# Will this change to a Trainium2 kernel pass its check?

The kernel runs 3 model parts in a row (unet, mamba780, pythia1b) on the 8 cores of one Trainium2 chip. It is written with Tile and Bass and kept as a source tree under src/, which a build step joins into one file. The check builds it, runs it in the instruction-level simulator with the race detector on, and compares the outputs with a reference. The source before the change passes.

## The change

~~~diff
--- a/src/mamba/conv.py
+++ b/src/mamba/conv.py
@@ -1,16 +1,17 @@
 from src.common.kernel import ACT, ALU
 TAPS = (3, 4, 0, 1, 2)
 LEFT = 8
+PLACE = (1, 2, 0, 3, 4)
 def pad(k):
     k.dve.memset(k.sb["uS"][:, :, 0:LEFT], 0.0).then_inc(k.sem("mc.dv"), 1)
 def scale(k, x):
     v = k.dve
     v.wait_ge(k.sem("mn.dv"), 2)
-    v.wait_ge(k.sem("mj.pe"), 2 + x)
+    v.wait_ge(k.sem("mj.pe"), 2 + PLACE[x])
     v.tensor_tensor(k.sb["uS"][:, x, LEFT : LEFT + 384], k.ps[1 + x][:, 0:384], k.sb["Rb"][:], ALU.mult).then_inc(k.sem("mc.dv"), 1)
 def taps(k, x):
     pe, s = k.pe, k.sb
-    pe.wait_ge(k.sem("mc.dv"), 2 + x)
+    pe.wait_ge(k.sem("mc.dv"), 2 + PLACE[x])
     for j in range(4):
         at = LEFT - 3 + j
         mm = pe.matmul(k.ps[1 + x][:, 0:384], s["dg"][:, 4 * TAPS[x] + j], s["uS"][:, x, at : at + 384], start=(j == 0), stop=(j == 3))
--- a/src/mamba/decay.py
+++ b/src/mamba/decay.py
@@ -21,6 +21,10 @@
     v.wait_ge(dv, 3)
     na = s["na"][:].unsqueeze(1).to_broadcast([128, 3, 6])
     v.scalar_tensor_tensor(blocks(s["da"][:]), blocks(s["dt"][:]), -1.0, na, ALU.mult, ALU.mult).then_inc(dv, 1)
+    v.wait_ge(dv, 4)
+    v.tensor_copy(s["dah"][:], s["da"][:]).then_inc(dv, 1)
+    v.wait_ge(dv, 5)
+    v.tensor_tensor(s["dal"][:], s["da"][:], s["dah"][:], ALU.subtract).then_inc(dv, 1)
 def cumulate(k, bank):
     s, pe, v, a, dv, ac = k.sb, k.pe, k.dve, k.act, k.sem("md.dv"), k.sem("md.ac")
     pe.wait_ge(dv, 4)
@@ -29,28 +33,28 @@
     v.wait_ge(k.sem("md.pe"), 1)
     v.tensor_scalar(s["nrl"][:], bank[:, 0:18], -1.0, None, ALU.mult).then_inc(dv, 1)
     v.tensor_copy(s["tot"][:], bank[:, 18:36]).then_inc(dv, 1)
-    v.wait_ge(dv, 6)
+    v.wait_ge(dv, 8)
     v.tensor_tensor(s["de"][:], s["tot"][:], s["nrl"][:], ALU.add).then_inc(dv, 1)
-    a.wait_ge(dv, 7)
+    a.wait_ge(dv, 9)
     a.activation(s["er"][:], s["nrl"][:], ACT.Exp, scale=-1.0).then_inc(ac, 1)
     a.activation(s["de"][:], s["de"][:], ACT.Exp).then_inc(ac, 1)
     a.activation(s["et"][:], s["tot"][:], ACT.Exp).then_inc(ac, 1)
-def fades(k, ring):
+def fades(k, g, bank):
     s, pe, a, fp, fa = k.sb, k.pe, k.act, k.sem("mf.pe"), k.sem("mf.ac")
-    for g in range(5):
-        n = 4 if g < 4 else 2
-        bank = ring[g % 2]
-        if g == 0:
-            pe.wait_ge(k.sem("md.dv"), 7)
-        elif g >= 2:
-            pe.wait_ge(fa, 4 * (g - 1))
-        pe.matmul(bank[:, 0 : 128 * n], s["eye_bf"][:], s["mask4"][:, 0 : 128 * n], start=True, stop=False)
-        for i in range(n):
-            q = 4 * g + i
-            mm = pe.matmul(bank[:, 128 * i : 128 * i + 128], s["da"][:, q : q + 1].to_broadcast([128, 128]), s["tri"][:], start=False, stop=(i == n - 1))
-        mm.then_inc(fp, 1)
-        a.wait_ge(fp, g + 1)
-        for i in range(n):
-            q = 4 * g + i
-            a.activation(s["E"][:, q], bank[:, 128 * i : 128 * i + 128], ACT.Exp, bias=s["nrl"][:, q : q + 1]).then_inc(fa, 1)
+    n = 4 if g < 4 else 2
+    if g == 0:
+        pe.wait_ge(k.sem("md.dv"), 9)
+    elif g >= 2:
+        pe.wait_ge(fa, 4 * (g - 1))
+    pe.matmul(bank[:, 0 : 128 * n], s["eye_bf"][:], s["mask4"][:, 0 : 128 * n], start=True, stop=False)
+    for i in range(n):
+        q = 4 * g + i
+        for term in ("dah", "dal"):
+            mm = pe.matmul(bank[:, 128 * i : 128 * i + 128], s[term][:, q : q + 1].to_broadcast([128, 128]), s["tri_bf"][:], start=False,
+                           stop=(i == n - 1 and term == "dal"))
+    mm.then_inc(fp, 1)
+    a.wait_ge(fp, g + 1)
+    for i in range(n):
+        q = 4 * g + i
+        a.activation(s["E"][:, q], bank[:, 128 * i : 128 * i + 128], ACT.Exp, bias=s["nrl"][:, q : q + 1]).then_inc(fa, 1)
 
--- a/src/mamba/gate.py
+++ b/src/mamba/gate.py
@@ -5,7 +5,7 @@
     k.act.activation(k.sb["sz"][:, c], bank[:, 0:MINE], ACT.Silu, scale=k.sb["rst"][:, c : c + 1]).then_inc(k.sem("mg.ac"), 1)
 def gate(k, c, bank):
     s, v, a = k.sb, k.dve, k.act
-    v.wait_ge(k.sem("ms.pe"), 8 - c)
+    v.wait_ge(k.sem("ms.pe"), 10 - 2 * c)
     v.wait_ge(k.sem("mg.ac"), 3 - c)
     y = bank[:, 0:MINE]
     if c:
@@ -26,17 +26,19 @@
         mm = pe.transpose(b[:, 128 * m : 128 * m + 128], s["mg"][:, c, 128 * m : 128 * m + 128], s["eye_bf"][:])
     mm.then_inc(k.sem("mg.pe"), 1)
     v.wait_ge(k.sem("mg.pe"), n)
-    for lo, hi in ((104, 128), (0, 104)) if c == 2 else ((0, 128),):
-        gain = s["gcol"][:, 14:17].unsqueeze(2).to_broadcast([128, 3, hi - lo])
-        src = b[:, 0:384].rearrange("p (m t) -> p m t", m=3)[:, :, lo:hi]
-        v.tensor_tensor(s["gT"][:, :, 128 * c + lo : 128 * c + hi], src, gain, ALU.mult).then_inc(k.sem("mg.t"), 1)
+    src = b[:, 0:384].rearrange("p (m t) -> p m t", m=3)
+    gain = s["gcol"][:, 14:17].unsqueeze(2)
+    if c == 2:
+        v.tensor_tensor(s["gT24"][:], src[:, :, 104:128], gain.to_broadcast([128, 3, 24]), ALU.mult).then_inc(k.sem("mg.t"), 1)
+    v.tensor_tensor(s["gT"][:, :, 128 * c : 128 * c + 128], src, gain.to_broadcast([128, 3, 128]), ALU.mult).then_inc(k.sem("mg.t"), 1)
 def send24(k):
     s, p = k.sb, k.pool
     how = dict(remote_sem=k.sem("mg.r24"), local_sem=k.sem("mg.l"))
     p.wait_ge(k.sem("mg.sq"), 1)
     p.remote_dma_broadcast_einops(s["ssg24"][:].unsqueeze(2), s["ssq"][104:128, 2:3], repeat="R p i -> S p R i", **how)
     p.wait_ge(k.sem("mg.t"), 1)
-    p.remote_dma_broadcast_einops(s["G24"][:], s["gT"][:, :, 360:384], repeat="R p m t -> S p (R m) t", **how)
+    dst = s["G24"][:].rearrange("p (r m) t -> p r (m t)", r=8)
+    p.remote_dma_broadcast_einops(dst, s["gT24"][:].rearrange("p m t -> p (m t)"), repeat="R p f -> S p R f", **how)
 def send(k):
     s, p = k.sb, k.pool
     how = dict(remote_sem=k.sem("mg.r"), local_sem=k.sem("mg.l"))
--- a/src/mamba/norm.py
+++ b/src/mamba/norm.py
@@ -2,17 +2,15 @@
 from src.common.kernel import ACT, ALU
 from src.mamba.config import CH, CHUNKS, EPS
 GATHER = 4
-SPLIT = (("mn.sqp", range(0, 2)), ("mn.sqd", range(2, 6)), ("mn.sqa", range(6, 10)))
+SPLIT = (("mn.sqd", range(0, 6)), ("mn.sqa", range(6, 10)))
 def squares(k):
     y, sq = k.sb["yT"], k.sb["sq"]
-    for eng in (k.pool, k.dve, k.act):
+    for eng in (k.dve, k.act):
         for piece, value in (("A", 48), ("F", 96), ("B", 48)):
             eng.wait_ge(arrival(k, GATHER, piece), value)
     for ch in SPLIT[0][1]:
-        k.pool.tensor_tensor(sq[:, ch], y[:, ch], y[:, ch], ALU.mult).then_inc(k.sem("mn.sqp"), 1)
+        k.dve.tensor_tensor(sq[:, ch], y[:, ch], y[:, ch], ALU.mult).then_inc(k.sem("mn.sqd"), 1)
     for ch in SPLIT[1][1]:
-        k.dve.tensor_tensor(sq[:, ch], y[:, ch], y[:, ch], ALU.mult).then_inc(k.sem("mn.sqd"), 1)
-    for ch in SPLIT[2][1]:
         k.act.activation(sq[:, ch], y[:, ch], ACT.Square).then_inc(k.sem("mn.sqa"), 1)
 def sums(k, bank):
     s, pe, v, tp, dv = k.sb, k.pe, k.dve, k.sem("mn.pe"), k.sem("mn.dv")
--- a/src/mamba/plan.py
+++ b/src/mamba/plan.py
@@ -6,6 +6,7 @@
 KC = CHUNKS + EXTRA
 PLAN = pack("CONST", 4096, [("tri", (P, 128), F32), ("ones_f", (P, 128), F32), ("mask4", (P, 512), BF), ("mask_f", (P, 512), F32)])
 PLAN += pack("MW", 0, [("win", (P, KC, WIDTH), BF)])
+PLAN += pack("CONST", 1632, [("tri_bf", (P, 128), BF), ("dah", (P, 18), BF), ("dal", (P, 18), BF)])
 PLAN += pack("MO", 0, [("wom", (P, 24, OUT), BF)])
 PLAN += pack("UG", 0, [("G", (P, 24, 384), BF)])
 PLAN += pack("UA", 6400, [
@@ -16,7 +17,7 @@
     ("link", (P, 384), BF), ("put2", (P, 2, 128), BF), ("y1a", (P, 3, OUT_A), BF), ("y1b", (P, 3, OUT_B), BF), ("xb", (P, 3, OUT_B), BF),
     ("G24", (P, 24, 24), BF), ("ssg24", (24, 8), F32), ("y24", (24, OUT), BF), ("x24", (24, OUT), BF)])
 PLAN += pack("MA", 0, [("sq", (P, CHUNKS, 384), BF)])
-PLAN += pack("MA", 0, [("sz", (P, 3, MINE), BF), ("mg", (P, 3, MINE), BF), ("gT", (P, 3, 384), BF), ("sqj", (P, MINE), BF)])
+PLAN += pack("MA", 0, [("sz", (P, 3, MINE), BF), ("mg", (P, 3, MINE), BF), ("gT", (P, 3, 384), BF), ("gT24", (P, 3, 24), BF), ("sqj", (P, MINE), BF)])
 PLAN += pack("MA", 7680, [("Rb", (P, 384), F32), ("uS", (P, 5, 392), BF), ("valT", (P, 3, 384), BF), ("putT", (P, 384), BF), ("getT", (P, 384), BF)])
 PLAN += pack("MA", 16992, [
     ("dg", (P, 20, 128), BF), ("dskip", (P, 3, 128), BF), ("mvrow", (17, 128), BF), ("trow", (4, 640), BF), ("brow3", (1, 18), BF),
--- a/src/mamba/prep.py
+++ b/src/mamba/prep.py
@@ -41,6 +41,7 @@
     v.memset(s["wcol"][:, 0:1], 2.0)
     v.memset(s["wcol"][0:96, 1:2], 2.0)
     v.memset(s["wcol"][0:16, 8:10], 2.0)
+    v.tensor_copy(s["tri_bf"][:], s["tri"][:])
     v.tensor_copy(s["sel"][:], s["selx"][:]).then_inc(dv, 1)
 def diagonals(k):
     s, v = k.sb, k.dve
--- a/src/mamba/ssd.py
+++ b/src/mamba/ssd.py
@@ -4,10 +4,24 @@
     return ap.rearrange("p (h e) -> p h e", h=HEADS)
 def over(col, c, n):
     return col[:, HEADS * c : HEADS * c + HEADS].unsqueeze(2).to_broadcast([128, HEADS, n])
+def link(k, bank):
+    s, pe, a, v = k.sb, k.pe, k.act, k.dve
+    pe.wait_ge(k.sem("mc.ac"), 2)
+    for c in range(3):
+        t = slice(128 * c, 128 * c + 128)
+        mm = pe.matmul(bank[:, t], s["putT"][:, t], s["getT"][:, t])
+    mm.then_inc(k.sem("ms.pe"), 1)
+    a.wait_ge(k.sem("ms.pe"), 1)
+    a.copy(s["link"][:], bank[:, 0:384]).then_inc(k.sem("ms.ac"), 1)
+    v.wait_ge(k.sem("ms.ac"), 1)
+    for c in range(3):
+        v.wait_ge(k.sem("mf.ac"), 6 * c + 6)
+        e = s["E"][:, 6 * c : 6 * c + 6]
+        v.tensor_tensor(e, e, s["link"][:, 128 * c : 128 * c + 128].unsqueeze(1).to_broadcast([128, HEADS, 128]), ALU.mult).then_inc(k.sem("ms.dv"), 1)
 def turn(k):
-    s, pe, sp, ac = k.sb, k.pe, k.sem("ms.pe"), k.sem("mc.ac")
+    s, pe, sp = k.sb, k.pe, k.sem("ms.pe")
     b4, b5, eye = k.ps[4][:].bitcast(BF), k.ps[5][:].bitcast(BF), s["eye_bf"]
-    pe.wait_ge(ac, 5)
+    pe.wait_ge(k.sem("mc.ac"), 5)
     for c in range(3):
         for m in range(3):
             dst = (b4[:, 512 * c : 512 * c + 384] if c < 2 else b5[:, 0:384])[:, 128 * m : 128 * m + 128]
@@ -17,36 +31,23 @@
     for c in range(2):
         mm = pe.transpose(b5[:, 512 + 128 * c : 640 + 128 * c], s["putT"][:, 128 * c : 128 * c + 128], eye[:])
     mm.then_inc(sp, 1)
-    for c in range(3):
-        t = slice(128 * c, 128 * c + 128)
-        mm = pe.matmul(k.ps[3][:, t], s["putT"][:, t], s["getT"][:, t])
-    mm.then_inc(sp, 1)
 def values(k):
-    s, v, a, sp, dv, ac = k.sb, k.dve, k.act, k.sem("ms.pe"), k.sem("ms.dv"), k.sem("ms.ac")
+    s, v, a, sp, dv = k.sb, k.dve, k.act, k.sem("ms.pe"), k.sem("ms.dv")
     b4, b5 = k.ps[4][:].bitcast(BF), k.ps[5][:].bitcast(BF)
-    v.wait_ge(k.sem("md.dv"), 3)
-    for c in range(3):
-        v.wait_ge(sp, 1 if c < 2 else 2)
-        src = b4[:, 512 * c : 512 * c + 384] if c < 2 else b5[:, 0:384]
-        v.tensor_tensor(heads(s["vald"][:, c]), heads(src), over(s["dt"], c, HEAD), ALU.mult).then_inc(dv, 1)
+    a.wait_ge(sp, 3)
+    a.copy(s["put2"][:].rearrange("p c n -> p (c n)"), b5[:, 512:768]).then_inc(k.sem("ms.ac"), 1)
+    v.wait_ge(sp, 2)
+    for c in range(2):
+        v.tensor_tensor(heads(s["vald"][:, c]), heads(b4[:, 512 * c : 512 * c + 384]), over(s["dt"], c, HEAD), ALU.mult).then_inc(dv, 1)
     v.wait_ge(k.sem("md.ac"), 7)
     for c in range(2):
-        v.wait_ge(dv, c + 1)
+        v.wait_ge(dv, 4 + c)
         v.tensor_tensor(heads(s["vald2"][:, c]), heads(s["vald"][:, c]), over(s["de"], c, HEAD), ALU.mult).then_inc(dv, 1)
-    a.wait_ge(sp, 3)
-    a.copy(s["link"][:], k.ps[3][:, 0:384]).then_inc(ac, 1)
-    a.wait_ge(dv, 3)
-    a.copy(s["put2"][:].rearrange("p c n -> p (c n)"), b5[:, 512:768]).then_inc(ac, 1)
-def mask(k, c):
-    s, v = k.sb, k.dve
-    v.wait_ge(k.sem("mf.ac"), 6 * c + 6)
-    v.wait_ge(k.sem("ms.ac"), 1)
-    e = s["E"][:, 6 * c : 6 * c + 6]
-    link = s["link"][:, 128 * c : 128 * c + 128].unsqueeze(1).to_broadcast([128, HEADS, 128])
-    v.tensor_tensor(e, e, link, ALU.mult).then_inc(k.sem("ms.dv"), 1)
+    v.wait_ge(k.sem("ms.ac"), 2)
+    v.tensor_tensor(heads(s["vald"][:, 2]), heads(b5[:, 0:384]), over(s["dt"], 2, HEAD), ALU.mult).then_inc(dv, 1)
 def states(k, bank1, bank2):
     s, pe, v, sp, dv = k.sb, k.pe, k.dve, k.sem("ms.pe"), k.sem("ms.dv")
-    pe.wait_ge(dv, 5)
+    pe.wait_ge(dv, 7)
     pe.wait_ge(k.sem("ms.ac"), 2)
     for c, bank in enumerate((bank1, bank2)):
         pe.matmul(bank[:, 0:MINE], s["put2"][:, c], s["vald2"][:, c]).then_inc(sp, 1)
@@ -58,17 +59,20 @@
     v.tensor_tensor(s["S2"][:], s["Rb"][:], bank2[:, 0:MINE], ALU.add).then_inc(dv, 1)
 def inside(k, c, bank):
     s, pe = k.sb, k.pe
-    pe.wait_ge(k.sem("ms.dv"), 8 - c)
+    pe.wait_ge(k.sem("ms.dv"), 8)
     for m in range(3):
         pe.matmul(bank[:, 128 * m : 128 * m + 128], s["valT"][:, m, 128 * c : 128 * c + 128], s["dskip"][:, m], start=(m == 0), stop=False, skip_group_check=True)
     for h in range(HEADS):
         mm = pe.matmul(bank[:, HEAD * h : HEAD * h + HEAD], s["E"][:, 6 * c + h], s["vald"][:, c, HEAD * h : HEAD * h + HEAD],
                        start=False, stop=(h == HEADS - 1), skip_group_check=True)
     mm.then_inc(k.sem("ms.pe"), 1)
+def carried_pe(k, c, bank):
+    k.pe.wait_ge(k.sem("ms.dv"), 11)
+    k.pe.matmul(bank[:, 0:MINE], k.sb["getT"][:, 128 * c : 128 * c + 128], k.sb["S2" if c == 2 else "S1"][:]).then_inc(k.sem("ms.pe"), 1)
+def carried_dve(k, c, bank):
+    k.dve.wait_ge(k.sem("ms.pe"), 11 - 2 * c)
+    k.dve.tensor_tensor(heads(k.sb["ysum"][:, c - 1]), heads(bank[:, 0:MINE]), over(k.sb["er"], c, HEAD), ALU.mult).then_inc(k.sem("ms.dv"), 1)
 def carried(k, c, bank):
-    s, pe, v, n = k.sb, k.pe, k.dve, 3 - c
-    pe.wait_ge(k.sem("ms.dv"), 11)
-    pe.matmul(bank[:, 0:MINE], s["getT"][:, 128 * c : 128 * c + 128], s["S2" if c == 2 else "S1"][:]).then_inc(k.sem("ms.pe"), 1)
-    v.wait_ge(k.sem("ms.pe"), 8 + n)
-    v.tensor_tensor(heads(s["ysum"][:, c - 1]), heads(bank[:, 0:MINE]), over(s["er"], c, HEAD), ALU.mult).then_inc(k.sem("ms.dv"), 1)
+    carried_pe(k, c, bank)
+    carried_dve(k, c, bank)
 
--- a/src/schedule.py
+++ b/src/schedule.py
@@ -52,54 +52,62 @@
     proj.begin(k)
     got = output.send_rows(k, y0)
     proj.dt(k, b[0])
+    proj.channels(k, b[3], 384)
+    norm.sums(k, b[7])
     for x in range(2):
         proj.channels(k, b[1 + x], 768 + 128 * x)
-    norm.sums(k, b[7])
-    proj.channels(k, b[3], 384)
     norm.spread(k, b[6])
     decay.steps(k, b[0])
     m_conv.pad(k)
+    m_conv.scale(k, 2)
+    decay.cumulate(k, b[0])
     for x in range(2):
         m_conv.scale(k, x)
-    decay.cumulate(k, b[0])
-    for m in (1, 2):
+    for g, m in ((0, 1), (1, 2)):
+        decay.fades(k, g, (b[7], b[0])[g % 2])
         proj.channels(k, b[3 + m], 384 + 128 * m)
-    for x in (2, 3, 4):
+    for x in (3, 4):
         m_conv.scale(k, x)
-    decay.fades(k, (b[7], b[0]))
+    for g, tiles in ((2, (0, 1)), (3, (2,)), (4, (3, 4))):
+        decay.fades(k, g, (b[7], b[0])[g % 2])
+        for x in tiles:
+            m_conv.taps(k, x)
     load_table(k, SILU)
     for x in range(5):
-        m_conv.taps(k, x)
         m_conv.activate(k, x)
-    for i, bank, sem, value in ((2, b[6], "mn.dv", 2), (1, b[1], "mc.ac", 1), (0, b[2], "mc.ac", 2)):
-        proj.gate(k, bank, i, sem, value)
-    k.pe.wait_ge(k.sem("mf.ac"), 18)
-    m_output.residual24(k, b[7])
-    m_output.residual(k, b[0])
+    proj.gate(k, b[6], 2, "mn.dv", 2)
+    ssd.link(k, b[7])
+    ssd.turn(k)
+    proj.gate(k, b[1], 1, "mc.ac", 1)
+    m_output.residual24(k, b[0])
+    m_output.residual(k, b[3])
     k.sp.wait_ge(k.sem("mo.xp"), 1)
-    stream.issue(k, pythia.L_PO, pythia.last(k))
-    ssd.turn(k)
+    weights = pythia.last(k)
     ssd.values(k)
-    for c in (2, 1, 0):
-        ssd.mask(k, c)
+    proj.gate(k, b[2], 0, "mc.ac", 2)
+    stream.issue(k, pythia.L_PO, weights[0:2])
+    gate.silu(k, 2, b[6])
     ssd.states(k, b[7], b[0])
-    for i, bank in ((2, b[6]), (1, b[1]), (0, b[2])):
+    for i, bank in ((1, b[1]), (0, b[2])):
         gate.silu(k, i, bank)
     ssd.inside(k, 2, b[4])
     ssd.carried(k, 2, b[7])
     gate.gate(k, 2, b[4])
     ssd.inside(k, 1, b[5])
-    ssd.carried(k, 1, b[0])
+    ssd.carried_pe(k, 1, b[0])
     ssd.inside(k, 0, b[3])
     gate.turn(k, 2, b[6])
+    ssd.carried_dve(k, 1, b[0])
     gate.send24(k)
     for c, bank, out in ((1, b[5], b[1]), (0, b[3], b[2])):
         gate.gate(k, c, bank)
         gate.turn(k, c, out)
-    gate.send(k)
     k.pe.wait_ge(k.sem("mg.out"), 1)
     m_output.last24(k, b[4])
     m_output.hand_over(k)
+    gate.send(k)
+    k.sp.wait_ge(k.sem("mo.r"), 32)
+    stream.issue(k, pythia.L_DN1, weights[2:])
     k.sp.wait_ge(k.sem("un.own"), 16)
     on_rank0_wait(k, "un.rows", got)
 def pythia_layer(k, y1):
~~~

## Review

The diff adds tri_bf, dah and dal at CONST offset 1632 and gT24 before sqj in the MA group of src/mamba/plan.py. Which offsets, sizes and neighbouring tiles do the lines of that file give for CONST and MA, and what does its pack call take as arguments?

~~~text
$ cat -n src/mamba/plan.py | sed -n '1,60p'
1	from concourse import bass
2	from src.common.arena import pack
3	from src.common.kernel import BF, F32, P
4	from src.mamba.config import BC, CHUNKS, DT, EXTRA, MINE, OUT, OUT_A, OUT_B, U, WIDTH, Z
5	from src.unet.plan import LOADS as UNET_LOADS
6	KC = CHUNKS + EXTRA
7	PLAN = pack("CONST", 4096, [("tri", (P, 128), F32), ("ones_f", (P, 128), F32), ("mask4", (P, 512), BF), ("mask_f", (P, 512), F32)])
8	PLAN += pack("MW", 0, [("win", (P, KC, WIDTH), BF)])
9	PLAN += pack("MO", 0, [("wom", (P, 24, OUT), BF)])
10	PLAN += pack("UG", 0, [("G", (P, 24, 384), BF)])
11	PLAN += pack("UA", 6400, [
12	    ("E", (P, 18, 128), BF), ("vald", (P, 3, MINE), BF), ("vald2", (P, 2, MINE), BF), ("S1", (P, MINE), BF), ("S2", (P, MINE), BF),
13	    ("ysum", (P, 2, MINE), F32)])
14	PLAN += pack("UA", 19456, [("wcol", (P, 10), BF), ("sel", (P, 4, OUT_B), BF)])
15	PLAN += pack("UG", 18432, [
16	    ("link", (P, 384), BF), ("put2", (P, 2, 128), BF), ("y1a", (P, 3, OUT_A), BF), ("y1b", (P, 3, OUT_B), BF), ("xb", (P, 3, OUT_B), BF),
17	    ("G24", (P, 24, 24), BF), ("ssg24", (24, 8), F32), ("y24", (24, OUT), BF), ("x24", (24, OUT), BF)])
18	PLAN += pack("MA", 0, [("sq", (P, CHUNKS, 384), BF)])
19	PLAN += pack("MA", 0, [("sz", (P, 3, MINE), BF), ("mg", (P, 3, MINE), BF), ("gT", (P, 3, 384), BF), ("sqj", (P, MINE), BF)])
20	PLAN += pack("MA", 7680, [("Rb", (P, 384), F32), ("uS", (P, 5, 392), BF), ("valT", (P, 3, 384), BF), ("putT", (P, 384), BF), ("getT", (P, 384), BF)])
21	PLAN += pack("MA", 16992, [
22	    ("dg", (P, 20, 128), BF), ("dskip", (P, 3, 128), BF), ("mvrow", (17, 128), BF), ("trow", (4, 640), BF), ("brow3", (1, 18), BF),
23	    ("gcol", (P, 17), F32), ("tapc", (P, 20), F32), ("b18", (P, 18), F32), ("skc", (P, 3), F32), ("rst", (P, 3), F32),
24	    ("dx", (P, 18), F32), ("dl", (P, 18), F32), ("dt", (P, 18), F32), ("da", (P, 18), F32), ("na", (P, 6), F32), ("nrl", (P, 18), F32),
25	    ("tot", (P, 18), F32), ("er", (P, 18), F32), ("de", (P, 18), F32), ("et", (P, 18), F32), ("ssq", (P, 3), F32),
26	    ("ssg", (P, 8, 3), F32), ("rs", (P, 3), F32), ("rs24", (24, 1), F32), ("selx", (P, 4, OUT_B), F32)])
27	EARLY = UNET_LOADS
28	FIRST = EARLY + 1
29	L_Z, L_ZX, L_U, L_UX, L_BC, L_BCX, L_DT, L_DTX, L_O = range(FIRST, FIRST + 9)
30	LOADS = FIRST + 9
31	def _rows(dst, src):
32	    by = src.rearrange("(r q) n -> r q n", q=160)
33	    return [(dst[:, 0:8], src.rearrange("(r q) n -> q r n", q=160)[0:128])] + [(dst[:, 8 + h], by[:, 128 + h : 160 : 2]) for h in range(2)]
34	def _extra(dst, src):
35	    last = src[1408:1440].rearrange("(c h) n -> c h n", h=2)
36	    return [(dst[:, 10], src[1280:1408]), (dst[0:96, 11], src[1440:1536]), (dst[0:16, 12:14], last)]
37	def loads(k):
38	    win, w = k.sb["win"], {x: k.ins[f"mamba780_w_{x}"] for x in ("z", "u", "dt")}
39	    mine = w["u"][:, bass.ds(k.rank(k.sp) * MINE, MINE)]
40	    out = []
41	    for at, n, src in ((Z, MINE, w["z"]), (U, MINE, mine), (BC, 256, w["u"][:, 3072:3328]), (DT, 6, w["dt"])):
42	        out += [_rows(win[:, :, at : at + n], src[0:1280]), _extra(win[:, :, at : at + n], src)]
43	    return out
44	def output_loads(k):
45	    w, rank = k.sb["wom"], k.rank(k.sp)
46	    by = k.ins["mamba780_w_o"].rearrange("(k p) n -> p k n", p=128)
47	    a, b = by[:, :, bass.ds(rank * OUT_A, OUT_A)], by[:, :, bass.ds(rank * OUT_B + 1280, OUT_B)]
48	    return [[(w[:, 0:12, 0:OUT_A], a[:, 0:12]), (w[:, 12:24, 0:OUT_A], a[:, 12:24]), (w[:, :, OUT_A:OUT], b)]]
49	def vectors(k):
50	    s, ins = k.sb, {x: k.ins[f"mamba780_{x}"] for x in ("g_a", "taps", "dt_bias", "a_log", "skip", "g_o")}
51	    g, r = ins["g_a"], s["mvrow"]
52	    by = g[0:1280].rearrange("(r q) -> r q", q=160)
53	    out = [(r[0:8, :], by[:, 0:128], False)]
54	    out += [(r[8 + h : 9 + h, :].rearrange("o (r c) -> o r c", r=8), by[:, 128 + h : 160 : 2].unsqueeze(0), True) for h in range(2)]
55	    out += [(r[10:11, :], g[1280:1408].unsqueeze(0), False), (r[11:12, 0:96], g[1440:1536].unsqueeze(0), False)]
56	    out += [(r[12 + h : 13 + h, 0:16], g[1408 + h : 1440 : 2].unsqueeze(0), True) for h in range(2)]
57	    out += [(r[14:17, :], ins["g_o"].rearrange("(m p) -> m p", p=128), False)]
58	    mine = ins["taps"][:, bass.ds(k.rank(k.act) * MINE, MINE)]
59	    out += [(s["trow"][:, 0:384], mine, False), (s["trow"][:, 384:640], ins["taps"][:, 3072:3328], False)]
60	    return out + [(s["brow3"][:, 6 * i : 6 * i + 6], ins[x].unsqueeze(0), False) for i, x in enumerate(("dt_bias", "a_log", "skip"))]
~~~

src/mamba/plan.py lines 7, 19 and 20 put tri at CONST 4096, sz at MA 0 and Rb at MA 7680; pack comes from src.common.arena (line 2), so its alignment is not shown yet. Which packs in src/ share CONST and UG, and where are pack, MINE and tile classes such as Rb or sqj used?

~~~text
$ grep -rnE '"CONST"|def pack|^\s+return out$|align|"MA"|"UG"|"UA"|\bMINE =|MINE,.*=|"(Rb|sqj|ssg24|gT|G24|tri|link|put2|dskip)"\]' src
src/mamba/norm.py:36:    k.dve.tensor_copy(s["Rb"][:], bank[:, 0:384]).then_inc(k.sem("mn.dv"), 1)
src/mamba/config.py:3:MINE = HEADS * HEAD
src/mamba/output.py:38:        mm = pe.matmul(bank[0:24, 0:OUT], s["G24"][:, kk], s["wom"][:, kk], start=(kk == 0), stop=(kk == 23))
src/mamba/output.py:41:    scale(k, s["rs24"][:], s["ssg24"][:], k.sem("mo.dv24"), 3, k.sem("mo.pool24"))
src/mamba/decay.py:27:    pe.matmul(bank[:, 0:18], s["tri"][:], s["da"][:])
src/mamba/decay.py:50:            mm = pe.matmul(bank[:, 128 * i : 128 * i + 128], s["da"][:, q : q + 1].to_broadcast([128, 128]), s["tri"][:], start=False, stop=(i == n - 1))
src/mamba/gate.py:20:    a.activation(s["sqj"][:], s["mg"][:, c], ACT.Square, accum_out=s["ssq"][:, c : c + 1]).then_inc(k.sem("mg.sq"), 1)
src/mamba/gate.py:32:        v.tensor_tensor(s["gT"][:, :, 128 * c + lo : 128 * c + hi], src, gain, ALU.mult).then_inc(k.sem("mg.t"), 1)
src/mamba/gate.py:37:    p.remote_dma_broadcast_einops(s["ssg24"][:].unsqueeze(2), s["ssq"][104:128, 2:3], repeat="R p i -> S p R i", **how)
src/mamba/gate.py:39:    p.remote_dma_broadcast_einops(s["G24"][:], s["gT"][:, :, 360:384], repeat="R p m t -> S p (R m) t", **how)
src/mamba/gate.py:46:    p.remote_dma_broadcast_einops(s["G"][:], s["gT"][:], repeat="R p m t -> S p (R m) t", **how)
src/mamba/plan.py:7:PLAN = pack("CONST", 4096, [("tri", (P, 128), F32), ("ones_f", (P, 128), F32), ("mask4", (P, 512), BF), ("mask_f", (P, 512), F32)])
src/mamba/plan.py:10:PLAN += pack("UG", 0, [("G", (P, 24, 384), BF)])
src/mamba/plan.py:11:PLAN += pack("UA", 6400, [
src/mamba/plan.py:14:PLAN += pack("UA", 19456, [("wcol", (P, 10), BF), ("sel", (P, 4, OUT_B), BF)])
src/mamba/plan.py:15:PLAN += pack("UG", 18432, [
src/mamba/plan.py:18:PLAN += pack("MA", 0, [("sq", (P, CHUNKS, 384), BF)])
src/mamba/plan.py:19:PLAN += pack("MA", 0, [("sz", (P, 3, MINE), BF), ("mg", (P, 3, MINE), BF), ("gT", (P, 3, 384), BF), ("sqj", (P, MINE), BF)])
src/mamba/plan.py:20:PLAN += pack("MA", 7680, [("Rb", (P, 384), F32), ("uS", (P, 5, 392), BF), ("valT", (P, 3, 384), BF), ("putT", (P, 384), BF), ("getT", (P, 384), BF)])
src/mamba/plan.py:21:PLAN += pack("MA", 16992, [
src/mamba/plan.py:43:    return out
src/mamba/conv.py:10:    v.tensor_tensor(k.sb["uS"][:, x, LEFT : LEFT + 384], k.ps[1 + x][:, 0:384], k.sb["Rb"][:], ALU.mult).then_inc(k.sem("mc.dv"), 1)
src/mamba/ssd.py:37:    a.copy(s["link"][:], k.ps[3][:, 0:384]).then_inc(ac, 1)
src/mamba/ssd.py:39:    a.copy(s["put2"][:].rearrange("p c n -> p (c n)"), b5[:, 512:768]).then_inc(ac, 1)
src/mamba/ssd.py:45:    link = s["link"][:, 128 * c : 128 * c + 128].unsqueeze(1).to_broadcast([128, HEADS, 128])
src/mamba/ssd.py:52:        pe.matmul(bank[:, 0:MINE], s["put2"][:, c], s["vald2"][:, c]).then_inc(sp, 1)
src/mamba/ssd.py:55:    v.tensor_tensor(heads(s["Rb"][:]), heads(bank1[:, 0:MINE]), over(s["et"], 1, HEAD), ALU.mult).then_inc(dv, 1)
src/mamba/ssd.py:58:    v.tensor_tensor(s["S2"][:], s["Rb"][:], bank2[:, 0:MINE], ALU.add).then_inc(dv, 1)
src/mamba/ssd.py:63:        pe.matmul(bank[:, 128 * m : 128 * m + 128], s["valT"][:, m, 128 * c : 128 * c + 128], s["dskip"][:, m], start=(m == 0), stop=False, skip_group_check=True)
src/mamba/prep.py:18:    k.act.dma_start(out=k.sb["tri"][:], in_=table[:, 0:128]).then_inc(ld, 16)
src/mamba/prep.py:51:        mm = v.tensor_scalar(s["dskip"][:, m], s["eye_bf"][:], s["skc"][:, m : m + 1], None, ALU.mult)
src/pythia/plan.py:7:PLAN += pack("MA", 0, [("kp", (P, TOK, HEAD), BF)])
src/pythia/plan.py:11:PLAN += pack("UA", 2560, [("xrow", (TOK, 128 * OWN), BF)])
src/pythia/plan.py:12:PLAN += pack("UA", 6400, [
src/pythia/plan.py:17:PLAN += pack("MA", 7680, [("rv", (P, 8, 2 * TOK), F32), ("y2row", (TOK, 2048), BF), ("po", (P, CHUNKS, TOK), F32), ("ysl", (P, 2, TOK), F32),
src/common/arena.py:10:def pack(region, byte, tensors):
src/unet/config.py:2:MINE = CH // 8
src/unet/plan.py:5:    ("eye", (P, 128), F32, "CONST", 0),
src/unet/plan.py:6:    ("groups", (P, 512), BF, "CONST", 512),
src/unet/plan.py:7:    ("groups_f", (P, 512), F32, "UA", 14944),
(82 lines in all)
~~~

sqj (gate.py:20), Rb (norm.py:36, conv.py:10, ssd.py:55 and 58) and pack (src/common/arena.py:10) were located; the list stopped short of 82 lines, so users stay incomplete. How large is each region and does pack pad or check overlap, so that the CONST 1632 tiles and gT24 with sqj can be placed by bytes?

~~~text
$ cat -n src/common/arena.py | sed -n '1,60p'
1	from contextlib import contextmanager
2	from src.common.kernel import BF, F32, P
3	BASE, END = 16512, 229344
4	SIZES = dict(CONST=8192, UW=33280, UG=23040, UA=19968, MO=9216, PK=49152, MA=27648, MW=28928, YT=7680, SPARE=5600)
5	START, _at = {}, BASE
6	for _name, _size in SIZES.items():
7	    START[_name] = _at
8	    _at += _size
9	assert _at <= END, _at
10	def pack(region, byte, tensors):
11	    rows = []
12	    for name, shape, dtype in tensors:
13	        size = 2 if dtype == BF else 4
14	        for n in shape[1:]:
15	            size *= n
16	        rows.append((name, shape, dtype, region, byte))
17	        byte += (size + 31) // 32 * 32
18	    assert byte <= SIZES[region], (region, name, byte)
19	    return rows
20	def place(k, plan):
21	    for name, shape, dtype, region, byte in plan:
22	        k.sb[name] = k.nc.alloc_sbuf_tensor_at(name, list(shape), dtype, offset=START[region] + byte)
23	def banks(k):
24	    for i in range(8):
25	        k.ps[i] = k.nc.alloc_psum_tensor(f"bank{i}", [P, 512], F32)
26	@contextmanager
27	def section(k, name, dram=()):
28	    k.sb.touched, k.ps.touched, done = frozenset(), frozenset(), {}
29	    with k.tc.tile_critical(name=name, done=done):
30	        yield
31	        fins = {k.sem(f"{name}.{e}"): eng for e, eng in (("pe", k.pe), ("act", k.act), ("dve", k.dve), ("pool", k.pool), ("sp", k.sp))}
32	        tiles = [t[:] for t in (*(k.sb[n] for n in sorted(k.sb.touched)), *(k.ps[i] for i in sorted(k.ps.touched)), *dram)]
33	        for fin, eng in fins.items():
34	            eng.nop().then_inc(fin, 1)
35	            done[(fin, 1)] = tiles
~~~

The same grep showed src/pythia/plan.py:7-17 placing kp, xrow and rv in MA and UA, regions that mamba tiles use as well. Which pythia tiles and weight slots lie over CONST 1632, UG or MA, and how does pythia.last, which the diff now splits in two, list its L_PO and later weights?

~~~text
$ cat -n src/pythia/plan.py | sed -n '1,60p'
1	from src.common.arena import pack
2	from src.common.kernel import BF, F32, P
3	from src.mamba.plan import EARLY, LOADS as MAMBA_LOADS
4	from src.pythia.config import CHUNKS, HEAD, NROWS, OWN, TOK, UP
5	PLAN = pack("PK", 0, [("kT", (P, 2, TOK, 128), BF), ("pwq", (P, CHUNKS, HEAD), BF), ("pwk", (P, CHUNKS, HEAD), BF), ("pwv", (P, CHUNKS, HEAD), BF),
6	                      ("vp", (P, TOK, HEAD), BF)])
7	PLAN += pack("MA", 0, [("kp", (P, TOK, HEAD), BF)])
8	PLAN += pack("UW", 0, [("wup", (P, CHUNKS, 128 * UP), BF)])
9	PLAN += [("wdown", (P, UP, 2048), BF, "MW", 0), ("pwo", (P, 2, 2048), BF, "MW", 32768)]
10	PLAN += pack("SPARE", 4352, [("prow", (NROWS, 128), BF), ("bvrow", (1, HEAD), BF), ("pcol", (P, NROWS), F32), ("rot", (64, 64), BF)])
11	PLAN += pack("UA", 2560, [("xrow", (TOK, 128 * OWN), BF)])
12	PLAN += pack("UA", 6400, [
13	    ("xh", (TOK, 128 * OWN), BF), ("xhT", (P, OWN, TOK), BF), ("xT", (P, CHUNKS, TOK), BF), ("ha", (P, CHUNKS, TOK), BF), ("hm", (P, CHUNKS, TOK), BF),
14	    ("pt1", (P, CHUNKS, TOK), F32), ("pt2", (P, CHUNKS, TOK), F32), ("qk", (P, 2, 2, TOK), BF), ("prod", (P, 2, TOK), F32), ("vn", (TOK, HEAD), BF),
15	    ("sS", (P, TOK), F32), ("pe1", (TOK, 129), F32), ("pn", (TOK, 130), BF), ("pT", (P, TOK), BF), ("dg24", (TOK, TOK), BF), ("mixT", (P, 2, TOK), BF),
16	    ("upb", (P, UP, TOK), F32), ("hid", (P, UP, TOK), BF), ("eye8", (P, 128), BF)])
17	PLAN += pack("MA", 7680, [("rv", (P, 8, 2 * TOK), F32), ("y2row", (TOK, 2048), BF), ("po", (P, CHUNKS, TOK), F32), ("ysl", (P, 2, TOK), F32),
18	                          ("y2s", (TOK, HEAD), BF), ("lnst", (TOK, 24), F32), ("lnmv", (TOK, 2), F32), ("lnr", (TOK, 1), F32), ("smx", (TOK, 4), F32)])
19	L_KP = EARLY
20	L_Q, L_K, L_V, L_VP, L_UP0, L_UP1, L_PO, L_DN0, L_DN1 = range(MAMBA_LOADS, MAMBA_LOADS + 9)
21	def _thirds(dst, src, cuts):
22	    return [(dst[:, a:b], src[:, a:b]) for a, b in zip(cuts, cuts[1:])]
23	def _rows(x):
24	    return x.rearrange("(k p) n -> p k n", p=128)
25	def early(k):
26	    past = k.ins["pythia1b_k_past"].rearrange("b o s e -> s (b o) e")
27	    return [_thirds(k.sb["kp"], past, (0, 8, 16, 24))]
28	def resident(k):
29	    out = [_thirds(k.sb[f"pw{x}"], _rows(k.ins[f"pythia1b_w_{x}"]), (0, 6, 11, 16)) for x in "qkv"]
30	    return out + [_thirds(k.sb["vp"], k.ins["pythia1b_v_past"].rearrange("b o s e -> s (b o) e"), (0, 8, 16, 24))]
31	def up(k, half):
32	    cuts = (0, 3, 6, 8) if half == 0 else (8, 11, 14, 16)
33	    return [_thirds(k.sb["wup"], _rows(k.ins["pythia1b_w_up"]), cuts)]
34	def last(k):
35	    o, dn = _rows(k.ins["pythia1b_w_o"]), _rows(k.ins["pythia1b_w_down"])
36	    w = k.sb["pwo"]
37	    out = [[(w[:, 0], o[:, 0]), (w[:, 1, 0:1024], o[:, 1, 0:1024]), (w[:, 1, 1024:2048], o[:, 1, 1024:2048])]]
38	    return out + [_thirds(k.sb["wdown"], dn, cuts) for cuts in ((0, 2, 3, 4), (4, 6, 7, 8))]
~~~

By arena.py:4-17 the regions follow one another and pack rounds each tile's size up to a multiple of 32 bytes; pythia/plan.py:9 and 34-38 put wdown at MW 0, where win lies, and pwo at MW 32768, past the 28928 bytes of MW; weights[0:2] load pwo and wdown[:, 0:4]. Does proj.gate, which the diff moves behind residual for bank 2, read win and yT, and what do its waits and increments give?

~~~text
$ cat -n src/mamba/proj.py | sed -n '1,50p'
1	from src.common.exchange import arrival
2	from src.mamba.config import CHUNKS, DT, MINE, WIDTH, Z
3	from src.mamba.norm import GATHER
4	def begin(k):
5	    for piece, value in (("A", 48), ("F", 96), ("B", 48)):
6	        k.pe.wait_ge(arrival(k, GATHER, piece), value)
7	    k.pe.wait_ge(k.sem("mp.w"), 14)
8	    k.pe.wait_ge(k.sem("un.y"), 4)
9	def dt(k, bank):
10	    s, pe = k.sb, k.pe
11	    for i in range(3):
12	        for ch in range(CHUNKS):
13	            mm = pe.matmul(bank[:, 6 * i : 6 * i + 6], s["yT"][:, ch, 128 * i : 128 * i + 128], s["win"][:, ch, DT:WIDTH], start=(ch == 0), stop=(ch == 9))
14	    mm.then_inc(k.sem("mj.pe"), 1)
15	def channels(k, bank, first):
16	    for ch in range(CHUNKS):
17	        mm = k.pe.matmul(bank[:, 0:384], k.sb["win"][:, ch, first : first + 128], k.sb["yT"][:, ch], start=(ch == 0), stop=(ch == 9))
18	    mm.then_inc(k.sem("mj.pe"), 1)
19	def gate(k, bank, i, sem, value):
20	    k.pe.wait_ge(k.sem(sem), value)
21	    for ch in range(CHUNKS):
22	        mm = k.pe.matmul(bank[:, 0:384], k.sb["yT"][:, ch, 128 * i : 128 * i + 128], k.sb["win"][:, ch, Z : Z + MINE], start=(ch == 0), stop=(ch == 9))
23	    mm.then_inc(k.sem("mj.pe"), 1)
~~~

From src/schedule.py in the diff, the SP wait on mo.xp stands after m_output.residual24 and residual, whose code is in src/mamba/output.py (grep named lines 38 and 41). Which engine increments mo.xp and mo.r, after which reads, and which PE order does that leave for win, yT and banks 0 and 3?

~~~text
$ cat -n src/mamba/output.py | sed -n '1,75p'
1	from src.common.exchange import to_rank0
2	from src.common.kernel import ALU, AXIS, BF
3	from src.common.stream import RING, TURN, ring
4	from src.mamba.config import EPS, INNER, OUT, OUT_A, OUT_B
5	from src.mamba.plan import L_O
6	PICK = (0, 1, 8, 9)
7	def residual(k, bank):
8	    s, pe = k.sb, k.pe
9	    for c in range(3):
10	        for i, ch in enumerate(PICK):
11	            mm = pe.matmul(bank[:, OUT_B * c : OUT_B * c + OUT_B], s["yT"][:, ch, 128 * c : 128 * c + 128], s["sel"][:, i], start=(i == 0), stop=(i == 3))
12	    mm.then_inc(k.sem("mo.xp"), 1)
13	    k.dve.wait_ge(k.sem("mo.xp"), 1)
14	    k.dve.tensor_copy(s["xb"][:].rearrange("p c n -> p (c n)"), bank[:, 0 : 3 * OUT_B]).then_inc(k.sem("mo.x"), 1)
15	def residual24(k, bank):
16	    s, pe, b, eye = k.sb, k.pe, bank[:].bitcast(BF), k.sb["eye_bf"]
17	    pe.transpose(b[0:24, 0:128], s["x0"][:, 360:384], eye[:])
18	    pe.transpose(b[0:24, 128:160], s["x1"][64:96, 104:128], eye[64:96, 64:96])
19	    for i, ch in enumerate(PICK):
20	        mm = pe.matmul(bank[0:24, 128 : 128 + OUT_B], s["yT"][:, ch, 360:384], s["sel"][:, i], start=(i == 0), stop=(i == 3))
21	    mm.then_inc(k.sem("mo.pe24"), 1)
22	    v = k.dve
23	    v.wait_ge(k.sem("mo.pe24"), 1)
24	    v.tensor_copy(s["x24"][:, 0:OUT_A], b[0:24, 0:OUT_A])
25	    v.tensor_copy(s["x24"][:, OUT_A:OUT], bank[0:24, 128 : 128 + OUT_B]).then_inc(k.sem("mo.dv24"), 1)
26	def scale(k, out, sums, dv, value, pool):
27	    v = k.dve
28	    v.tensor_reduce(out, sums, AXIS.X, ALU.add).then_inc(dv, 1)
29	    v.wait_ge(dv, value - 1)
30	    v.tensor_scalar(out, out, 1.0 / INNER, EPS, ALU.mult, ALU.add).then_inc(dv, 1)
31	    k.pool.wait_ge(dv, value)
32	    k.pool.tensor_tensor(out, out, k.sb["neghalf"][0 : out.shape[0], 0:1], ALU.pow).then_inc(pool, 1)
33	def last24(k, bank):
34	    s, pe, v = k.sb, k.pe, k.dve
35	    pe.wait_ge(ring(k, L_O), TURN * (L_O // RING + 1))
36	    pe.wait_ge(k.sem("mg.r24"), 32)
37	    for kk in range(24):
38	        mm = pe.matmul(bank[0:24, 0:OUT], s["G24"][:, kk], s["wom"][:, kk], start=(kk == 0), stop=(kk == 23))
39	    mm.then_inc(k.sem("mo.pe24"), 1)
40	    v.wait_ge(k.sem("mg.r24"), 32)
41	    scale(k, s["rs24"][:], s["ssg24"][:], k.sem("mo.dv24"), 3, k.sem("mo.pool24"))
42	    v.wait_ge(k.sem("mo.pool24"), 1)
43	    v.wait_ge(k.sem("mo.pe24"), 2)
44	    v.scalar_tensor_tensor(s["y24"][:], bank[0:24, 0:OUT], s["rs24"][:], s["x24"][:], ALU.mult, ALU.add).then_inc(k.sem("mo.dv24"), 1)
45	def hand_over(k):
46	    p, x, y = k.pool, k.sb["xrow"], k.sb["y24"]
47	    p.wait_ge(k.sem("mo.dv24"), 4)
48	    how = dict(remote_sem=k.sem("mo.r"), local_sem=k.sem("mg.l"), repeat="R p c -> S p (R c)")
49	    p.remote_dma_broadcast_einops(x[:, 0 : 8 * OUT_A], y[:, 0:OUT_A], **how)
50	    p.remote_dma_broadcast_einops(x[:, 8 * OUT_A :], y[:, OUT_A:OUT], **how)
51	def project(k, c, bank):
52	    s, pe, v, n = k.sb, k.pe, k.dve, 3 - c
53	    pe.wait_ge(k.sem("mg.r"), 32)
54	    for kk in range(24):
55	        mm = pe.matmul(bank[:, 0:OUT], s["G"][:, kk, 128 * c : 128 * c + 128], s["wom"][:, kk], start=(kk == 0), stop=(kk == 23))
56	    mm.then_inc(k.sem("mo.pe"), 1)
57	    v.wait_ge(k.sem("mg.r"), 32)
58	    rs = s["rs"][:, c : c + 1]
59	    scale(k, rs, s["ssg"][:, :, c], k.sem("mo.dv"), 2 * n, k.sem("mo.pool"))
60	    v.wait_ge(k.sem("mo.x"), 1)
61	    v.wait_ge(k.sem("mo.pool"), n)
62	    v.wait_ge(k.sem("mo.pe"), n)
63	    v.scalar_tensor_tensor(s["y1a"][:, c], bank[:, 0:OUT_A], rs, s["xt"][:, c], ALU.mult, ALU.add)
64	    v.scalar_tensor_tensor(s["y1b"][:, c], bank[:, OUT_A:OUT], rs, s["xb"][:, c], ALU.mult, ALU.add).then_inc(k.sem("mo.y"), 1)
65	def rows(k, dram):
66	    a, b = k.sb["y1a"][:], k.sb["y1b"][:]
67	    out = dram.rearrange("(i p) c -> p i c", p=128)
68	    first = 8 * OUT_A
69	    def moves(r):
70	        return [(out[:, :, OUT_A * r : OUT_A * r + OUT_A], a), (out[:, :, first + OUT_B * r : first + OUT_B * r + OUT_B], b)]
71	    k.pool.wait_ge(k.sem("mo.y"), 3)
72	    k.sp.wait_ge(k.sem("mo.y"), 3)
73	    for dst, src in moves(0):
74	        k.sp.dma_start(out=dst, in_=src).then_inc(k.sem("mo.own"), 16)
75	    return to_rank0(k, moves, "mo.rows")
~~~

output.py:7-14 lets PE raise mo.xp straight after residual and proj.py:19-23 has PE read win and yT, so gate 0, queued behind residual, is not covered by mo.xp; output.py:3 names src.common.stream. Which lines show what stream.issue waits for, and which engines and counts ms.dv, ms.pe, mo.xp, mj.pe and mc.ac have?

~~~text
$ grep -rnE 'def issue|def ring|stream\.issue|^(RING|TURN) |"(ms\.dv|ms\.pe|ms\.ac|mo\.xp|mj\.pe|mc\.ac|mo\.r)"' src
src/mamba/proj.py:14:    mm.then_inc(k.sem("mj.pe"), 1)
src/mamba/proj.py:18:    mm.then_inc(k.sem("mj.pe"), 1)
src/mamba/proj.py:23:    mm.then_inc(k.sem("mj.pe"), 1)
src/mamba/output.py:12:    mm.then_inc(k.sem("mo.xp"), 1)
src/mamba/output.py:13:    k.dve.wait_ge(k.sem("mo.xp"), 1)
src/mamba/output.py:48:    how = dict(remote_sem=k.sem("mo.r"), local_sem=k.sem("mg.l"), repeat="R p c -> S p (R c)")
src/mamba/decay.py:8:    v.wait_ge(k.sem("mj.pe"), 1)
src/mamba/gate.py:4:    k.act.wait_ge(k.sem("mj.pe"), 9 - c)
src/mamba/gate.py:8:    v.wait_ge(k.sem("ms.pe"), 8 - c)
src/mamba/gate.py:12:        v.wait_ge(k.sem("ms.dv"), 14 - c)
src/mamba/conv.py:9:    v.wait_ge(k.sem("mj.pe"), 2 + x)
src/mamba/conv.py:22:    a.activation(out, k.ps[1 + x][:, 0:384], ACT.Silu).then_inc(k.sem("mc.ac"), 1)
src/mamba/ssd.py:8:    s, pe, sp, ac = k.sb, k.pe, k.sem("ms.pe"), k.sem("mc.ac")
src/mamba/ssd.py:25:    s, v, a, sp, dv, ac = k.sb, k.dve, k.act, k.sem("ms.pe"), k.sem("ms.dv"), k.sem("ms.ac")
src/mamba/ssd.py:43:    v.wait_ge(k.sem("ms.ac"), 1)
src/mamba/ssd.py:46:    v.tensor_tensor(e, e, link, ALU.mult).then_inc(k.sem("ms.dv"), 1)
src/mamba/ssd.py:48:    s, pe, v, sp, dv = k.sb, k.pe, k.dve, k.sem("ms.pe"), k.sem("ms.dv")
src/mamba/ssd.py:50:    pe.wait_ge(k.sem("ms.ac"), 2)
src/mamba/ssd.py:61:    pe.wait_ge(k.sem("ms.dv"), 8 - c)
src/mamba/ssd.py:67:    mm.then_inc(k.sem("ms.pe"), 1)
src/mamba/ssd.py:70:    pe.wait_ge(k.sem("ms.dv"), 11)
src/mamba/ssd.py:71:    pe.matmul(bank[:, 0:MINE], s["getT"][:, 128 * c : 128 * c + 128], s["S2" if c == 2 else "S1"][:]).then_inc(k.sem("ms.pe"), 1)
src/mamba/ssd.py:72:    v.wait_ge(k.sem("ms.pe"), 8 + n)
src/mamba/ssd.py:73:    v.tensor_tensor(heads(s["ysum"][:, c - 1]), heads(bank[:, 0:MINE]), over(s["er"], c, HEAD), ALU.mult).then_inc(k.sem("ms.dv"), 1)
src/pythia/norm.py:5:    v.wait_ge(k.sem("mo.r"), 32)
src/pythia/norm.py:19:    for src, bank, sem, value in (("xrow", bank_x, "mo.r", 32), ("xh", bank_h, "pn.dv", 7)):
src/schedule.py:13:    stream.issue(k, 0, weights[0 : unet.L_Q])
src/schedule.py:22:    stream.issue(k, unet.L_Q, weights[unet.L_Q :])
src/schedule.py:23:    stream.issue(k, pythia.L_KP, pythia.early(k))
src/schedule.py:30:    stream.issue(k, mamba.FIRST, mamba.loads(k))
src/schedule.py:38:    stream.issue(k, mamba.L_O, mamba.output_loads(k))
src/schedule.py:39:    stream.issue(k, pythia.L_Q, pythia.resident(k))
src/schedule.py:48:    stream.issue(k, pythia.L_UP0, pythia.up(k, 0))
src/schedule.py:49:    stream.issue(k, pythia.L_UP1, pythia.up(k, 1))
src/schedule.py:74:    for i, bank, sem, value in ((2, b[6], "mn.dv", 2), (1, b[1], "mc.ac", 1), (0, b[2], "mc.ac", 2)):
src/schedule.py:79:    k.sp.wait_ge(k.sem("mo.xp"), 1)
src/schedule.py:80:    stream.issue(k, pythia.L_PO, pythia.last(k))
src/common/stream.py:1:RING = 8
src/common/stream.py:2:TURN = 48
src/common/stream.py:3:def ring(k, i):
(42 lines in all)
~~~

output.py:3 imports from src.common.stream, and the diff passes weights[0:2] and weights[2:] to stream.issue in src/schedule.py. Does stream.issue add a wait of its own on PE progress or only on earlier DMA turns, and which queue carries the loads?

~~~text
$ cat -n src/common/stream.py | sed -n '1,50p'
1	RING = 8
2	TURN = 48
3	def ring(k, i):
4	    return k.sem(f"w{i % RING}")
5	def issue(k, first, loads):
6	    for i, parts in enumerate(loads, first):
7	        assert len(parts) == 3
8	        if i >= RING:
9	            k.sp.wait_ge(ring(k, i), TURN * (i // RING))
10	        for dst, src in parts:
11	            k.sp.dma_start(out=dst, in_=src).then_inc(ring(k, i), 16)
~~~

stream.py:5-11 shows that issue waits on ring counts alone, so gate 0 on PE and the loads into MW stay unordered after mo.xp. The diff also moves gate.send behind hand_over, while PE waits for mg.out before last24. Who increments mg.out, and what do gate, turn, send24 and send wait for around sqj and gT24?

~~~text
$ cat -n src/mamba/gate.py | sed -n '1,60p'
1	from src.common.kernel import ACT, ALU, BF
2	from src.mamba.config import MINE
3	def silu(k, c, bank):
4	    k.act.wait_ge(k.sem("mj.pe"), 9 - c)
5	    k.act.activation(k.sb["sz"][:, c], bank[:, 0:MINE], ACT.Silu, scale=k.sb["rst"][:, c : c + 1]).then_inc(k.sem("mg.ac"), 1)
6	def gate(k, c, bank):
7	    s, v, a = k.sb, k.dve, k.act
8	    v.wait_ge(k.sem("ms.pe"), 8 - c)
9	    v.wait_ge(k.sem("mg.ac"), 3 - c)
10	    y = bank[:, 0:MINE]
11	    if c:
12	        v.wait_ge(k.sem("ms.dv"), 14 - c)
13	        v.tensor_tensor(s["ysum"][:, c - 1], y, s["ysum"][:, c - 1], ALU.add).then_inc(k.sem("mg.dv"), 1)
14	        v.wait_ge(k.sem("mg.dv"), 3 - c)
15	        y = s["ysum"][:, c - 1]
16	    v.tensor_tensor(s["mg"][:, c], y, s["sz"][:, c], ALU.mult).then_inc(k.sem("mg.out"), 1)
17	    a.wait_ge(k.sem("mg.out"), 3 - c)
18	    if c < 2:
19	        a.wait_ge(k.sem("mg.sq"), 2 - c)
20	    a.activation(s["sqj"][:], s["mg"][:, c], ACT.Square, accum_out=s["ssq"][:, c : c + 1]).then_inc(k.sem("mg.sq"), 1)
21	def turn(k, c, bank):
22	    s, pe, v, n = k.sb, k.pe, k.dve, 3 - c
23	    b = bank[:].bitcast(BF)
24	    pe.wait_ge(k.sem("mg.out"), n)
25	    for m in range(3):
26	        mm = pe.transpose(b[:, 128 * m : 128 * m + 128], s["mg"][:, c, 128 * m : 128 * m + 128], s["eye_bf"][:])
27	    mm.then_inc(k.sem("mg.pe"), 1)
28	    v.wait_ge(k.sem("mg.pe"), n)
29	    for lo, hi in ((104, 128), (0, 104)) if c == 2 else ((0, 128),):
30	        gain = s["gcol"][:, 14:17].unsqueeze(2).to_broadcast([128, 3, hi - lo])
31	        src = b[:, 0:384].rearrange("p (m t) -> p m t", m=3)[:, :, lo:hi]
32	        v.tensor_tensor(s["gT"][:, :, 128 * c + lo : 128 * c + hi], src, gain, ALU.mult).then_inc(k.sem("mg.t"), 1)
33	def send24(k):
34	    s, p = k.sb, k.pool
35	    how = dict(remote_sem=k.sem("mg.r24"), local_sem=k.sem("mg.l"))
36	    p.wait_ge(k.sem("mg.sq"), 1)
37	    p.remote_dma_broadcast_einops(s["ssg24"][:].unsqueeze(2), s["ssq"][104:128, 2:3], repeat="R p i -> S p R i", **how)
38	    p.wait_ge(k.sem("mg.t"), 1)
39	    p.remote_dma_broadcast_einops(s["G24"][:], s["gT"][:, :, 360:384], repeat="R p m t -> S p (R m) t", **how)
40	def send(k):
41	    s, p = k.sb, k.pool
42	    how = dict(remote_sem=k.sem("mg.r"), local_sem=k.sem("mg.l"))
43	    p.wait_ge(k.sem("mg.t"), 4)
44	    p.wait_ge(k.sem("mg.sq"), 3)
45	    p.remote_dma_broadcast_einops(s["ssg"][:], s["ssq"][:], repeat="R p i -> S p R i", **how)
46	    p.remote_dma_broadcast_einops(s["G"][:], s["gT"][:], repeat="R p m t -> S p (R m) t", **how)
~~~

gate.py:16 has DVE raise mg.out in gate, so PE's wait before last24 needs no send and opens no cycle; sqj on ACT (line 20) follows mg.out. Still open are the CONST bytes from 1632 and where yT lies. Which lines place tiles in CONST and YT, and which read SPLIT or mn.sqp?

~~~text
$ grep -rnE 'CONST|"YT"|"MW"|SPLIT|mn\.sq|"mc\.dv"|"eye_bf", ' src
src/mamba/norm.py:5:SPLIT = (("mn.sqp", range(0, 2)), ("mn.sqd", range(2, 6)), ("mn.sqa", range(6, 10)))
src/mamba/norm.py:11:    for ch in SPLIT[0][1]:
src/mamba/norm.py:12:        k.pool.tensor_tensor(sq[:, ch], y[:, ch], y[:, ch], ALU.mult).then_inc(k.sem("mn.sqp"), 1)
src/mamba/norm.py:13:    for ch in SPLIT[1][1]:
src/mamba/norm.py:14:        k.dve.tensor_tensor(sq[:, ch], y[:, ch], y[:, ch], ALU.mult).then_inc(k.sem("mn.sqd"), 1)
src/mamba/norm.py:15:    for ch in SPLIT[2][1]:
src/mamba/norm.py:16:        k.act.activation(sq[:, ch], y[:, ch], ACT.Square).then_inc(k.sem("mn.sqa"), 1)
src/mamba/norm.py:19:    for name, chunks in SPLIT:
src/mamba/plan.py:7:PLAN = pack("CONST", 4096, [("tri", (P, 128), F32), ("ones_f", (P, 128), F32), ("mask4", (P, 512), BF), ("mask_f", (P, 512), F32)])
src/mamba/plan.py:8:PLAN += pack("MW", 0, [("win", (P, KC, WIDTH), BF)])
src/mamba/conv.py:5:    k.dve.memset(k.sb["uS"][:, :, 0:LEFT], 0.0).then_inc(k.sem("mc.dv"), 1)
src/mamba/conv.py:10:    v.tensor_tensor(k.sb["uS"][:, x, LEFT : LEFT + 384], k.ps[1 + x][:, 0:384], k.sb["Rb"][:], ALU.mult).then_inc(k.sem("mc.dv"), 1)
src/mamba/conv.py:13:    pe.wait_ge(k.sem("mc.dv"), 2 + x)
src/pythia/plan.py:9:PLAN += [("wdown", (P, UP, 2048), BF, "MW", 0), ("pwo", (P, 2, 2048), BF, "MW", 32768)]
src/common/arena.py:4:SIZES = dict(CONST=8192, UW=33280, UG=23040, UA=19968, MO=9216, PK=49152, MA=27648, MW=28928, YT=7680, SPARE=5600)
src/unet/plan.py:5:    ("eye", (P, 128), F32, "CONST", 0),
src/unet/plan.py:6:    ("groups", (P, 512), BF, "CONST", 512),
src/unet/plan.py:8:    ("eye_bf", (P, 128), BF, "CONST", 2560),
src/unet/plan.py:9:    ("ones_bf", (P, 128), BF, "CONST", 2816),
src/unet/plan.py:31:    ("gn_hi", (P, 4), BF, "CONST", 1536),
src/unet/plan.py:32:    ("gn_lo", (P, 4), BF, "CONST", 1568),
src/unet/plan.py:33:    ("gn_ms", (P, 2), F32, "CONST", 1600),
src/unet/plan.py:50:    ("inv64", (P, 128), BF, "CONST", 3072),
src/unet/plan.py:51:    ("neghalf", (P, 128), F32, "CONST", 3456),
src/unet/plan.py:54:    ("yT", (P, CHUNKS, 384), BF, "YT", 0),
~~~

The diff's hunk of src/schedule.py begins at line 52, and the grep placed stream.issue for L_PO at line 80. What order of PE, SP and loads holds in lines 36 to 106, and does any other SP wait stand between residual and the loads into MW that could cover gate 0?

~~~text
$ cat -n src/schedule.py | sed -n '36,110p'
36	    k.pe.wait_ge(k.sem("pk.ac"), 6)
37	    after_gather(k, 2)
38	    stream.issue(k, mamba.L_O, mamba.output_loads(k))
39	    stream.issue(k, pythia.L_Q, pythia.resident(k))
40	    attention.run(k)
41	    conv.send(k, 3, "gB", 256)
42	    prep.gains(k, range(5, 10))
43	    prep.repeats(k)
44	    output.project(k)
45	def mamba_layer(k, y0):
46	    b = k.ps
47	    after_gather(k, 4)
48	    stream.issue(k, pythia.L_UP0, pythia.up(k, 0))
49	    stream.issue(k, pythia.L_UP1, pythia.up(k, 1))
50	    output.turn_rows(k)
51	    norm.squares(k)
52	    proj.begin(k)
53	    got = output.send_rows(k, y0)
54	    proj.dt(k, b[0])
55	    for x in range(2):
56	        proj.channels(k, b[1 + x], 768 + 128 * x)
57	    norm.sums(k, b[7])
58	    proj.channels(k, b[3], 384)
59	    norm.spread(k, b[6])
60	    decay.steps(k, b[0])
61	    m_conv.pad(k)
62	    for x in range(2):
63	        m_conv.scale(k, x)
64	    decay.cumulate(k, b[0])
65	    for m in (1, 2):
66	        proj.channels(k, b[3 + m], 384 + 128 * m)
67	    for x in (2, 3, 4):
68	        m_conv.scale(k, x)
69	    decay.fades(k, (b[7], b[0]))
70	    load_table(k, SILU)
71	    for x in range(5):
72	        m_conv.taps(k, x)
73	        m_conv.activate(k, x)
74	    for i, bank, sem, value in ((2, b[6], "mn.dv", 2), (1, b[1], "mc.ac", 1), (0, b[2], "mc.ac", 2)):
75	        proj.gate(k, bank, i, sem, value)
76	    k.pe.wait_ge(k.sem("mf.ac"), 18)
77	    m_output.residual24(k, b[7])
78	    m_output.residual(k, b[0])
79	    k.sp.wait_ge(k.sem("mo.xp"), 1)
80	    stream.issue(k, pythia.L_PO, pythia.last(k))
81	    ssd.turn(k)
82	    ssd.values(k)
83	    for c in (2, 1, 0):
84	        ssd.mask(k, c)
85	    ssd.states(k, b[7], b[0])
86	    for i, bank in ((2, b[6]), (1, b[1]), (0, b[2])):
87	        gate.silu(k, i, bank)
88	    ssd.inside(k, 2, b[4])
89	    ssd.carried(k, 2, b[7])
90	    gate.gate(k, 2, b[4])
91	    ssd.inside(k, 1, b[5])
92	    ssd.carried(k, 1, b[0])
93	    ssd.inside(k, 0, b[3])
94	    gate.turn(k, 2, b[6])
95	    gate.send24(k)
96	    for c, bank, out in ((1, b[5], b[1]), (0, b[3], b[2])):
97	        gate.gate(k, c, bank)
98	        gate.turn(k, c, out)
99	    gate.send(k)
100	    k.pe.wait_ge(k.sem("mg.out"), 1)
101	    m_output.last24(k, b[4])
102	    m_output.hand_over(k)
103	    k.sp.wait_ge(k.sem("un.own"), 16)
104	    on_rank0_wait(k, "un.rows", got)
105	def pythia_layer(k, y1):
106	    b = k.ps
107	    p_output.begin(k)
108	    p_norm.statistics(k)
109	    p_norm.turn(k, b[0], b[3])
110	    p_norm.affine(k)
~~~

plan.py of unet ends gn_ms at CONST 1608, so 1632 to 2016 is free below eye_bf at 2560, and yT lies at YT 0. The cycle risk is left: do turn, values and states in ssd.py give the ms.pe, ms.ac and ms.dv counts that the changed waits name?

~~~text
$ cat -n src/mamba/ssd.py | sed -n '1,74p'
1	from src.common.kernel import ALU, BF
2	from src.mamba.config import HEAD, HEADS, MINE
3	def heads(ap):
4	    return ap.rearrange("p (h e) -> p h e", h=HEADS)
5	def over(col, c, n):
6	    return col[:, HEADS * c : HEADS * c + HEADS].unsqueeze(2).to_broadcast([128, HEADS, n])
7	def turn(k):
8	    s, pe, sp, ac = k.sb, k.pe, k.sem("ms.pe"), k.sem("mc.ac")
9	    b4, b5, eye = k.ps[4][:].bitcast(BF), k.ps[5][:].bitcast(BF), s["eye_bf"]
10	    pe.wait_ge(ac, 5)
11	    for c in range(3):
12	        for m in range(3):
13	            dst = (b4[:, 512 * c : 512 * c + 384] if c < 2 else b5[:, 0:384])[:, 128 * m : 128 * m + 128]
14	            mm = pe.transpose(dst, s["valT"][:, m, 128 * c : 128 * c + 128], eye[:])
15	        if c == 1:
16	            mm.then_inc(sp, 1)
17	    for c in range(2):
18	        mm = pe.transpose(b5[:, 512 + 128 * c : 640 + 128 * c], s["putT"][:, 128 * c : 128 * c + 128], eye[:])
19	    mm.then_inc(sp, 1)
20	    for c in range(3):
21	        t = slice(128 * c, 128 * c + 128)
22	        mm = pe.matmul(k.ps[3][:, t], s["putT"][:, t], s["getT"][:, t])
23	    mm.then_inc(sp, 1)
24	def values(k):
25	    s, v, a, sp, dv, ac = k.sb, k.dve, k.act, k.sem("ms.pe"), k.sem("ms.dv"), k.sem("ms.ac")
26	    b4, b5 = k.ps[4][:].bitcast(BF), k.ps[5][:].bitcast(BF)
27	    v.wait_ge(k.sem("md.dv"), 3)
28	    for c in range(3):
29	        v.wait_ge(sp, 1 if c < 2 else 2)
30	        src = b4[:, 512 * c : 512 * c + 384] if c < 2 else b5[:, 0:384]
31	        v.tensor_tensor(heads(s["vald"][:, c]), heads(src), over(s["dt"], c, HEAD), ALU.mult).then_inc(dv, 1)
32	    v.wait_ge(k.sem("md.ac"), 7)
33	    for c in range(2):
34	        v.wait_ge(dv, c + 1)
35	        v.tensor_tensor(heads(s["vald2"][:, c]), heads(s["vald"][:, c]), over(s["de"], c, HEAD), ALU.mult).then_inc(dv, 1)
36	    a.wait_ge(sp, 3)
37	    a.copy(s["link"][:], k.ps[3][:, 0:384]).then_inc(ac, 1)
38	    a.wait_ge(dv, 3)
39	    a.copy(s["put2"][:].rearrange("p c n -> p (c n)"), b5[:, 512:768]).then_inc(ac, 1)
40	def mask(k, c):
41	    s, v = k.sb, k.dve
42	    v.wait_ge(k.sem("mf.ac"), 6 * c + 6)
43	    v.wait_ge(k.sem("ms.ac"), 1)
44	    e = s["E"][:, 6 * c : 6 * c + 6]
45	    link = s["link"][:, 128 * c : 128 * c + 128].unsqueeze(1).to_broadcast([128, HEADS, 128])
46	    v.tensor_tensor(e, e, link, ALU.mult).then_inc(k.sem("ms.dv"), 1)
47	def states(k, bank1, bank2):
48	    s, pe, v, sp, dv = k.sb, k.pe, k.dve, k.sem("ms.pe"), k.sem("ms.dv")
49	    pe.wait_ge(dv, 5)
50	    pe.wait_ge(k.sem("ms.ac"), 2)
51	    for c, bank in enumerate((bank1, bank2)):
52	        pe.matmul(bank[:, 0:MINE], s["put2"][:, c], s["vald2"][:, c]).then_inc(sp, 1)
53	    v.wait_ge(sp, 4)
54	    v.tensor_copy(s["S1"][:], bank1[:, 0:MINE]).then_inc(dv, 1)
55	    v.tensor_tensor(heads(s["Rb"][:]), heads(bank1[:, 0:MINE]), over(s["et"], 1, HEAD), ALU.mult).then_inc(dv, 1)
56	    v.wait_ge(sp, 5)
57	    v.wait_ge(dv, 10)
58	    v.tensor_tensor(s["S2"][:], s["Rb"][:], bank2[:, 0:MINE], ALU.add).then_inc(dv, 1)
59	def inside(k, c, bank):
60	    s, pe = k.sb, k.pe
61	    pe.wait_ge(k.sem("ms.dv"), 8 - c)
62	    for m in range(3):
63	        pe.matmul(bank[:, 128 * m : 128 * m + 128], s["valT"][:, m, 128 * c : 128 * c + 128], s["dskip"][:, m], start=(m == 0), stop=False, skip_group_check=True)
64	    for h in range(HEADS):
65	        mm = pe.matmul(bank[:, HEAD * h : HEAD * h + HEAD], s["E"][:, 6 * c + h], s["vald"][:, c, HEAD * h : HEAD * h + HEAD],
66	                       start=False, stop=(h == HEADS - 1), skip_group_check=True)
67	    mm.then_inc(k.sem("ms.pe"), 1)
68	def carried(k, c, bank):
69	    s, pe, v, n = k.sb, k.pe, k.dve, 3 - c
70	    pe.wait_ge(k.sem("ms.dv"), 11)
71	    pe.matmul(bank[:, 0:MINE], s["getT"][:, 128 * c : 128 * c + 128], s["S2" if c == 2 else "S1"][:]).then_inc(k.sem("ms.pe"), 1)
72	    v.wait_ge(k.sem("ms.pe"), 8 + n)
73	    v.tensor_tensor(heads(s["ysum"][:, c - 1]), heads(bank[:, 0:MINE]), over(s["er"], c, HEAD), ALU.mult).then_inc(k.sem("ms.dv"), 1)
~~~

The lines of ssd.py give the counts that the changed waits name: ms.pe reaches 3 after turn with link first, ms.dv reaches 8 before states and 11 after, so no cycle was found there. What does the check report for gate 0, which reads win and yT while weights[0:2] are loaded?

## Verdict

1. The change puts proj.gate for bank 2 behind residual. proj.py:19-23 has PE read yT and win there.
2. Before, schedule.py:74-80 queued all three gates ahead of residual on PE, so mo.xp (output.py:12) also covered them before SP loaded L_PO.
3. Now PE raises mo.xp before gate 0. SP waits for that count and issues weights[0:2]; stream.py:5-11 adds ring waits alone. The emission order after ssd.values gives SP no wait on PE.
4. pythia/plan.py:9 and 34-38 put wdown[:, 0:4] on MW 0 to 16384 (4 x 2048 x 2), over win at MW 0 (mamba/plan.py:8). pwo starts at MW 32768; MW has 28928 bytes, so it starts at YT 3840, inside yT (unet/plan.py:54, arena.py:4-8). Nothing orders these writes with gate 0's reads.
5. sqj moves 160 bytes (144 rounded to 32) into Rb. ssd.py:58 reads Rb on DVE before gate.py:16 raises mg.out, for which ACT waits before line 20: closed against Rb. rv of pythia also starts at MA 7680; its writers were not read: open.
6. tri_bf, dah and dal take CONST 1632 to 2016, free between gn_ms and eye_bf: closed. Whether prep waits for tri before the copy is open.
7. mg.out comes from DVE in gate, and the ms counts fit: no cycle found. Step 4 weighs most: data race.

Forecast: data race.

## The check

~~~text
tile_stack_unet_mamba780_pythia1b.py: 34 modules, 1648 lines
E   concourse.bass_interp.WorkerRaceCondition: Worker process crashed during simulation: 1 (exit code 1), 2 (exit code 1), 3 (exit code 1), 4 (exit code 1), 5 (exit code 1), 6 (exit code 1), 7 (exit code 1), 8 (exit code 1)
E   Worker 1 raised bass_rust.RaceCondition: Single-core race (core 0)
E   WRITE(timed_kernel/pwo_215) without proper synchronization with prior op READ(timed_kernel/yT_143) which is PE instruction #943, but this WRITE is only synchronized with PE instructions through #937. The current op is SDMA packets on HWDGE queue of SP (qSPDynamicHW) engines 0,1,2,3,4,5,6,7,8,9,10,11,12,13,14,15 (#91 on engine 0).
E   Prior Instruction I-2226 :  PE Matmult out=[dt.float32@bank2_set:[[512, 128], [1, 384]]] in=[dt.bfloat16@timed_kernel/win_148_set+5150:[[14420, 128], [1, 384]], dt.bfloat16@timed_kernel/yT_143_set+1920:[[3840, 128], [1, 128]]] start_tensor_calc=False stop_tensor_calc=False tile_size=(128, 128) tile_position=(0, 0)  layer=timed_kernel
E   Current Instruction I-2232 :  SP DMACopy wait:S[w5]>=144 out=[dt.bfloat16@timed_kernel/pwo_215_set:[[4096, 128], [1, 2048]]] in=[dt.bfloat16@pythia1b_w_o_set:[[2048, 128], [1, 2048]]] queue=qSPDynamicHW mode=Copy oob_is_err=True cce_op=AluOpType.bypass single_packet=False ant_dge_precooked=True  update:S[w5]+=16 layer=timed_kernel
E   Prior READ AP: PhysicalAccessPattern(ap=[[3840, 128], [1, 128]], offset=1920, dtype=dt.bfloat16, dynamic_ap_info=None, memref='timed_kernel/yT_143', memsetref='timed_kernel/yT_143_set', shape_register=None, bass_ap=None)
E   Current WRITE AP: PhysicalAccessPattern(ap=[[4096, 128], [1, 2048]], offset=0, dtype=dt.bfloat16, dynamic_ap_info=None, memref='timed_kernel/pwo_215', memsetref='timed_kernel/pwo_215_set', shape_register=None, bass_ap=None)
E   Shadow view of prior READ:1313
E   Shadow view of current WRITE:1641
E   Prior Instruction Traceback:
E     File "test_sim_stack_unet_mamba780_pythia1b.py", line 1161, in test_tile_stack_unet_mamba780_pythia1b
E       _rtest()
E     File "test_sim_stack_unet_mamba780_pythia1b.py", line 867, in test_tile_stack_unet_mamba780_pythia1b
E       _ret = tile_stack_unet_mamba780_pythia1b_kernel(tc, ins, outs)
E     File "src/main.py:9, in tile_stack_unet_mamba780_pythia1b_kernel
E       schedule__run(common_kernel__Kernel(tc, ins, outs))
E     File "src/schedule.py:149, in schedule__run
E       schedule__mamba_layer(k, y0)
E     File "src/schedule.py:87, in schedule__mamba_layer
E       mamba_proj__gate(k, b[2], 0, "mc.ac", 2)
E     File "src/mamba/proj.py:22, in mamba_proj__gate
E       mm = k.pe.matmul(bank[:, 0:384], k.sb["yT"][:, ch, 128 * i : 128 * i + 128], k.sb["win"][:, ch, mamba_config__Z : mamba_config__Z + mamba_config__MINE], start=(ch == 0), stop=(ch == 9))
E   Current Instruction Traceback:
E     File "test_sim_stack_unet_mamba780_pythia1b.py", line 1161, in test_tile_stack_unet_mamba780_pythia1b
E       _rtest()
E     File "test_sim_stack_unet_mamba780_pythia1b.py", line 867, in test_tile_stack_unet_mamba780_pythia1b
E       _ret = tile_stack_unet_mamba780_pythia1b_kernel(tc, ins, outs)
E     File "src/main.py:9, in tile_stack_unet_mamba780_pythia1b_kernel
E       schedule__run(common_kernel__Kernel(tc, ins, outs))
E     File "src/schedule.py:149, in schedule__run
E       schedule__mamba_layer(k, y0)
E     File "src/schedule.py:88, in schedule__mamba_layer
E       common_stream__issue(k, pythia_plan__L_PO, weights[0:2])
E     File "src/common/stream.py:11, in common_stream__issue
E       k.sp.dma_start(out=dst, in_=src).then_inc(common_stream__ring(k, i), 16)
E   caused by RuntimeError: in instruction I-2232: OpDebugInfo(OpDebugInfoData { op_name: None, tensorizer_id: None, filename: Some("tile_stack_unet_mamba780_pythia1b.py"), lineno: Some(170), bass_funcname: Some("common_stream__issue"), kernel_name: Some("test_tile_stack_unet_mamba780_pythia1b:timed_kernel"), 
E   (The other workers' errors are in this exception's `raised`, and on stderr.)
1 failed
~~~

## Finding the cause

The check named the WRITE of pwo unsynchronized with PE's READ of yT in gate 0: PE ordered through #937, the read is #943. Which exact lines of the changed src/schedule.py, around 80 to 110, hold the SP wait, the weights list and gate 0 for the patch?

~~~text
$ cat -n src/schedule.py | sed -n '72,116p'
72	        decay.fades(k, g, (b[7], b[0])[g % 2])
73	        for x in tiles:
74	            m_conv.taps(k, x)
75	    load_table(k, SILU)
76	    for x in range(5):
77	        m_conv.activate(k, x)
78	    proj.gate(k, b[6], 2, "mn.dv", 2)
79	    ssd.link(k, b[7])
80	    ssd.turn(k)
81	    proj.gate(k, b[1], 1, "mc.ac", 1)
82	    m_output.residual24(k, b[0])
83	    m_output.residual(k, b[3])
84	    k.sp.wait_ge(k.sem("mo.xp"), 1)
85	    weights = pythia.last(k)
86	    ssd.values(k)
87	    proj.gate(k, b[2], 0, "mc.ac", 2)
88	    stream.issue(k, pythia.L_PO, weights[0:2])
89	    gate.silu(k, 2, b[6])
90	    ssd.states(k, b[7], b[0])
91	    for i, bank in ((1, b[1]), (0, b[2])):
92	        gate.silu(k, i, bank)
93	    ssd.inside(k, 2, b[4])
94	    ssd.carried(k, 2, b[7])
95	    gate.gate(k, 2, b[4])
96	    ssd.inside(k, 1, b[5])
97	    ssd.carried_pe(k, 1, b[0])
98	    ssd.inside(k, 0, b[3])
99	    gate.turn(k, 2, b[6])
100	    ssd.carried_dve(k, 1, b[0])
101	    gate.send24(k)
102	    for c, bank, out in ((1, b[5], b[1]), (0, b[3], b[2])):
103	        gate.gate(k, c, bank)
104	        gate.turn(k, c, out)
105	    k.pe.wait_ge(k.sem("mg.out"), 1)
106	    m_output.last24(k, b[4])
107	    m_output.hand_over(k)
108	    gate.send(k)
109	    k.sp.wait_ge(k.sem("mo.r"), 32)
110	    stream.issue(k, pythia.L_DN1, weights[2:])
111	    k.sp.wait_ge(k.sem("un.own"), 16)
112	    on_rank0_wait(k, "un.rows", got)
113	def pythia_layer(k, y1):
114	    b = k.ps
115	    p_output.begin(k)
116	    p_norm.statistics(k)
~~~

Apart from the named race, the trace left open whether src/mamba/prep.py waits for the tri load (line 18 there) before the new tensor_copy to tri_bf. Which semaphore and count does DVE await in the lines between that load and the copy?

~~~text
$ cat -n src/mamba/prep.py | sed -n '8,62p'
8	def columns_begin(k):
9	    k.dve.memset(k.sb["prow"][:], 0.0)
10	    k.dve.memset(k.sb["mvrow"][:], 0.0).then_inc(k.sem("mp.dv"), 1)
11	def dmas(k):
12	    ld = k.sem("mp.ld")
13	    table = k.nc.inline_tensor(second_table(MASK), name="second_table")
14	    pick = k.nc.inline_tensor(repeat_table().reshape(8 * 128, 128), name="repeat_table")
15	    k.act.wait_ge(k.sem("mp.dv"), 1)
16	    for dst, src, slow in vectors(k):
17	        k.act.dma_start(out=dst, in_=src, allow_slow_non_contiguous=slow).then_inc(ld, 16)
18	    k.act.dma_start(out=k.sb["tri"][:], in_=table[:, 0:128]).then_inc(ld, 16)
19	    k.act.dma_start(out=k.sb["ones_f"][:], in_=table[:, 128:256]).then_inc(ld, 16)
20	    k.act.dma_start(out=k.sb["mask_f"][:], in_=table[:, 256:768]).then_inc(ld, 16)
21	    mine = pick[bass.ds(k.rank(k.act) * 128, 128), :]
22	    k.act.dma_start(out=k.sb["selx"][:].rearrange("p i n -> p (i n)"), in_=mine).then_inc(ld, 16)
23	def columns(k, bank):
24	    s, pe, v, tp, dv = k.sb, k.pe, k.dve, k.sem("mp.pe"), k.sem("mp.dv")
25	    eye, b = s["eye_bf"], bank[:].bitcast(BF)
26	    pe.wait_ge(k.sem("mp.ld"), 16 * (NVEC + 4))
27	    pe.transpose(b[:, 0:17], s["mvrow"][:], eye[0:17, 0:17])
28	    for m in range(5):
29	        pe.transpose(b[:, 32 + 4 * m : 36 + 4 * m], s["trow"][:, 128 * m : 128 * m + 128], eye[0:4, 0:4])
30	    pe.matmul(bank[:, 64:82], s["ones_bf"][0:1, :], s["brow3"][:]).then_inc(tp, 1)
31	    v.memset(s["wcol"][:], 1.0)
32	    v.wait_ge(tp, 1)
33	    v.tensor_copy(s["mask4"][:], s["mask_f"][:]).then_inc(dv, 1)
34	    v.tensor_copy(s["gcol"][:], b[:, 0:17]).then_inc(dv, 1)
35	    v.tensor_copy(s["tapc"][:], b[:, 32:52]).then_inc(dv, 1)
36	    v.tensor_copy(s["b18"][:], bank[:, 64:82]).then_inc(dv, 1)
37	    v.wait_ge(dv, 5)
38	    v.tensor_copy(s["skc"][0:64, :], s["b18"][0:64, 12:18:2])
39	    v.tensor_copy(s["skc"][64:128, :], s["b18"][64:128, 13:18:2]).then_inc(dv, 1)
40	    v.wait_ge(dv, 6)
41	    v.memset(s["wcol"][:, 0:1], 2.0)
42	    v.memset(s["wcol"][0:96, 1:2], 2.0)
43	    v.memset(s["wcol"][0:16, 8:10], 2.0)
44	    v.tensor_copy(s["tri_bf"][:], s["tri"][:])
45	    v.tensor_copy(s["sel"][:], s["selx"][:]).then_inc(dv, 1)
46	def diagonals(k):
47	    s, v = k.sb, k.dve
48	    v.wait_ge(k.sem("mp.dv"), 7)
49	    for i in range(20):
50	        v.tensor_scalar(s["dg"][:, i], s["eye_bf"][:], s["tapc"][:, i : i + 1], None, ALU.mult)
51	    for m in range(3):
52	        mm = v.tensor_scalar(s["dskip"][:, m], s["eye_bf"][:], s["skc"][:, m : m + 1], None, ALU.mult)
53	    mm.then_inc(k.sem("mp.dv"), 1)
54	def gains(k, chunks):
55	    s, v = k.sb, k.dve
56	    for i in (L_Z, L_ZX, L_U, L_UX, L_BC, L_BCX, L_DT, L_DTX):
57	        v.wait_ge(ring(k, i), TURN * (i // RING + 1))
58	    for ch in chunks:
59	        v.tensor_scalar(s["win"][:, ch], s["win"][:, ch], s["gcol"][:, ch : ch + 1], None, ALU.mult).then_inc(k.sem("mp.w"), 1)
60	def repeats(k):
61	    s, v = k.sb, k.dve
62	    v.wait_ge(k.sem("mp.w"), 10)
~~~

The calls in the diff raise mj.pe once for dt, 5 times for channels and 3 times for gates, with gate 0 last. Which lines of the changed tree call proj.dt, proj.channels and proj.gate, so that the count 9 of mj.pe can be read off, and where else is mj.pe used?

~~~text
$ grep -rnE 'proj\.(dt|channels|gate)\(|mj\.pe|"mo\.xp"' src
src/mamba/proj.py:14:    mm.then_inc(k.sem("mj.pe"), 1)
src/mamba/proj.py:18:    mm.then_inc(k.sem("mj.pe"), 1)
src/mamba/proj.py:23:    mm.then_inc(k.sem("mj.pe"), 1)
src/mamba/output.py:12:    mm.then_inc(k.sem("mo.xp"), 1)
src/mamba/output.py:13:    k.dve.wait_ge(k.sem("mo.xp"), 1)
src/mamba/decay.py:8:    v.wait_ge(k.sem("mj.pe"), 1)
src/mamba/gate.py:4:    k.act.wait_ge(k.sem("mj.pe"), 9 - c)
src/mamba/conv.py:10:    v.wait_ge(k.sem("mj.pe"), 2 + PLACE[x])
src/schedule.py:54:    proj.dt(k, b[0])
src/schedule.py:55:    proj.channels(k, b[3], 384)
src/schedule.py:58:        proj.channels(k, b[1 + x], 768 + 128 * x)
src/schedule.py:68:        proj.channels(k, b[3 + m], 384 + 128 * m)
src/schedule.py:78:    proj.gate(k, b[6], 2, "mn.dv", 2)
src/schedule.py:81:    proj.gate(k, b[1], 1, "mc.ac", 1)
src/schedule.py:84:    k.sp.wait_ge(k.sem("mo.xp"), 1)
src/schedule.py:87:    proj.gate(k, b[2], 0, "mc.ac", 2)
~~~

The grep and the loops in the diff show the mj.pe increments as one for dt, five for channels and three for gates, with gate 0 the last in PE order; prep.py:26 and 32 put the tri load before the copy to tri_bf, closing that risk. Does SP waiting for mj.pe at 9 clear the race?

The message names the DMA write of pwo (PE known only through #937) against PE #943, gate 0's read of yT. In src/schedule.py PE queues residual (line 83) before gate 0 (line 87), which the change moved there. SP awaits mo.xp at line 84, raised by residual's last matmul (output.py:12), then issues weights[0:2] at line 88; stream.py:9 adds only ring turns. pwo lies over yT and wdown over win, so the loads may overwrite both while gate 0 reads. mj.pe counts 1 (line 54) + 1 (line 55) + 2 (line 58) + 2 (line 68) + 1 (line 78) + 1 (line 81) + 1 (line 87) = 9, and gate 0 brings the ninth, after residual in PE order.

~~~diff
--- a/src/schedule.py
+++ b/src/schedule.py
@@ -81,7 +81,7 @@
     proj.gate(k, b[1], 1, "mc.ac", 1)
     m_output.residual24(k, b[0])
     m_output.residual(k, b[3])
-    k.sp.wait_ge(k.sem("mo.xp"), 1)
+    k.sp.wait_ge(k.sem("mj.pe"), 9)
     weights = pythia.last(k)
     ssd.values(k)
     proj.gate(k, b[2], 0, "mc.ac", 2)
~~~

The race between pwo and yT should disappear, since SP now waits for gate 0's last matmul, which follows residual on PE. No cycle is expected, as gate 0 awaits mc.ac alone. The check likely passes; pythia's rv at MA 7680 remains unread and open.

~~~text
tile_stack_unet_mamba780_pythia1b.py: 34 modules, 1648 lines
Relative error of output 0 in the simulator: 2.764e-03
Relative error of output 1 in the simulator: 4.465e-03
Relative error of output 2 in the simulator: 5.294e-03
1 passed
~~~

## Why

In src/schedule.py the change queues proj.gate for bank 2 (gate 0) on PE behind residual, while SP still waits for mo.xp, which residual's last matmul raises (output.py:12). Gate 0 then reads yT and win (proj.py:22) while SP may already load pwo over part of yT and wdown[:, 0:4] over win. The check raised RaceCondition: the write of pwo was synchronized with PE only through #937, and the read of yT was #943. With SP waiting for mj.pe at 9, the count gate 0 brings, the check passed. The message names pwo and yT; the runs do not isolate the overlap of wdown and win.

Here the load of pwo failed when SP's wait named the earlier of residual and gate 0 in PE's queue, and held when it named the later one.

Read before the verdict: src/mamba/plan.py:1-60, src/common/arena.py:1-60, src/pythia/plan.py:1-60, src/mamba/proj.py:1-50, src/mamba/output.py:1-75, src/common/stream.py:1-50, src/mamba/gate.py:1-60, src/schedule.py:36-110, src/mamba/ssd.py:1-74.
